# Will this change to a Trainium2 kernel pass its check?

The kernel runs 3 model parts in a row (llama1b, internvit, internlm) on the 8 cores of one Trainium2 chip. It is written with Tile and Bass and kept as a source tree under src/, which a build step joins into one file. The check builds it, runs it in the instruction-level simulator with the race detector on, and compares the outputs with a reference. The source before the change passes.

## The change

~~~diff
--- a/src/common/rank0.py
+++ b/src/common/rank0.py
@@ -2,26 +2,30 @@
 from src.common.rows import first_row
 ENGINES = {rank: 16 if rank < 4 else 8 for rank in range(1, 8)}
 ARRIVALS = sum(ENGINES.values())
-def send(e, name, out, src, tensor, after):
-    g = e.nc.gpsimd
+def send(e, name, out, tensor, blocks, after):
+    g, first = e.nc.gpsimd, 112 - out.shape[1] if out.shape[1] > 16 else 16
+    pairs = [(lambda r, rw=rw, cols=cols: out[r, rw.start - first : rw.stop - first, cols], tensor[rw, cols]) for rw, cols in blocks]
     got, sent = e.gate("got_" + name, [out]), e.gate("sent_" + name, [tensor])
+    arrivals = ARRIVALS * len(pairs)
     e.pool.wait(*after)
     for arm in g.switch_core_id(n=512):
         rank = arm.logical % 8
         if rank:
             to = get_cc_xor_peer_info(arm.logical, rank, node_id_4=arm.node_id_4)
             assert bin(to.peer_dma_mask).count("1") == ENGINES[rank]
-            g.remote_dma(out[rank], src, got.sem, sent.sem, pid=to.peer_pid, routing_id=to.peer_routing_id, dma_engine_mask=to.peer_dma_mask)
-            g.sem_inc(got.sem, ARRIVALS)
+            for dst, src in pairs:
+                g.remote_dma(dst(rank), src, got.sem, sent.sem, pid=to.peer_pid, routing_id=to.peer_routing_id, dma_engine_mask=to.peer_dma_mask)
+            g.sem_inc(got.sem, arrivals)
             if ENGINES[rank] < 16:
-                g.sem_inc(sent.sem, 16 - ENGINES[rank])
+                g.sem_inc(sent.sem, (16 - ENGINES[rank]) * len(pairs))
         else:
-            g.sem_inc(sent.sem, 16)
-    e.at[name, "got"], e.at[name, "sent"] = got.raise_by(ARRIVALS), sent.raise_by(16)
+            g.sem_inc(sent.sem, 16 * len(pairs))
+    e.at[name, "got"], e.at[name, "sent"] = got.raise_by(arrivals), sent.raise_by(16 * len(pairs))
     own = e.gate("own_" + name, [out, tensor])
     e.sp.wait(*after)
-    e.nc.sync.dma_start(out=out[0], in_=src).then_inc(own.sem, 16)
-    e.at[name, "own"] = own.raise_by(16)
+    for dst, src in pairs:
+        e.nc.sync.dma_start(out=dst(0), in_=src).then_inc(own.sem, 16)
+        e.at[name, "own"] = own.raise_by(16)
 def store(e, pid, i, y, spans, **how):
     for lo, hi in spans:
         dst = e.outs[i][128 * (lo - i) : 128 * (hi - i), :].rearrange("(t c r) n -> c t r n", c=8, r=16)
--- a/src/orders.py
+++ b/src/orders.py
@@ -3,9 +3,9 @@
     H4 F5 S4 Q5 D4 R5 A0 T3 H5 M4 E0 S5 D5 T4 B0 V3 M5 V4 X3 T5 X4 W3 V5 W4 X5 W5"""
 HIDDEN = "G0 G1 G2 A1 E1 G3 B1 G4 G5 G6 G7 I0 I1 I2 I3 I4 I5 I6 I7"
 HAND_OVER = "L1 L2 L3 L4 a0 n0 L5 R0 p0 R1 a1 n1 R2 p1 R3"
+LAYER2_START = "Q0 Q1 v0"
 LAYER2 = """
-    Q0 Q1 v0 S0 S1 D0 M0 D1 S2 T0 D2 M1 S3 T1 M2 D3 S4 D4 V0 M3 T2 V1 M4 T3 X0 X1 V2 W0 W1 X2 T4 V3 W2 V4 X3 X4 W3 W4 N0 R4 P0 N1 R5 P1
-    U0 R6 G0 U1 Z0 Y2 Y3 Y0 y0 G1 z0 G2 Y1"""
-LAYER2_END = "G3 G4"
-LAYER3 = "K0 K1 Z1 Z2 J0 J1 O0 O1"
+    S0 S1 D0 M0 D1 S2 T0 D2 M1 S3 T1 M2 D3 S4 D4 V0 M3 T2 V1 M4 T3 X0 X1 V2 W0 W1 X2 T4 V3 W2 V4 X3 X4 W3 W4 N0 R4 P0 N1 R5 P1
+    U0 R6 G0 U1 Z0 Y2 Y3 Y0 y0 G1 z0 G2 Y1 G3 G4"""
+LAYER3 = "K0 Z1 | K1 Z2 | J0 J1 O0 O1"
 
--- a/src/schedule.py
+++ b/src/schedule.py
@@ -7,6 +7,7 @@
 from src.internlm import plan as lm_plan
 from src.internvit import plan as iv_plan
 from src.llama import plan, rotary
+LEFT, RIGHT = slice(0, 1024), slice(1024, 2048)
 FIRST_LOADS = 13
 def start(e):
     loads = [*plan.loads(e.ins), *iv_plan.loads(e.ins), *lm_plan.loads(e.ins)]
@@ -29,16 +30,19 @@
             steps.run_early(e, orders.ATTENTION1 + " " + orders.HIDDEN, pid, start(e))
             steps.run_late(e, orders.HAND_OVER)
         with section(e, "layer2"):
+            steps.run_late(e, orders.LAYER2_START)
+            rank0.send(e, "y0a", y0, a.y0, [(slice(16, 112), LEFT)], [e.at["y0", half, q] for half in range(2) for q in range(2)])
             steps.run_late(e, orders.LAYER2)
-            rank0.send(e, "y0", y0, a.y0[0:112, :], a.y0, [e.at["y0_all"]])
-            steps.run_late(e, orders.LAYER2_END)
+            rank0.send(e, "y0b", y0, a.y0, [(slice(0, 112), RIGHT), (slice(0, 16), LEFT)], [e.at["y0_all"]])
         rank0.store(e, pid, 0, y0, [(t, t + 1) for t in range(6)], max_dma_last_dim=8192)
         with section(e, "layer3"):
-            before, after = orders.LAYER3.split("Z2")
-            steps.run_late(e, before + "Z2")
-            rank0.send(e, "y1", y1, a.y1[0:112, :], a.y1, [e.at["y1", i] for i in range(3)])
-            steps.run_late(e, after)
-            rank0.send(e, "y2", y2, a.y2[16:32, :], a.y2, [e.at["y2", side, q] for side in range(2) for q in range(2)])
+            first, second, last = orders.LAYER3.split("|")
+            steps.run_late(e, first)
+            rank0.send(e, "y1a", y1, a.y1, [(slice(16, 48), LEFT)], [e.at["y1", 0], e.at["y1", 1]])
+            steps.run_late(e, second)
+            rank0.send(e, "y1b", y1, a.y1, [(slice(64, 112), LEFT)], [e.at["y1", 2]])
+            steps.run_late(e, last)
+            rank0.send(e, "y2", y2, a.y2, [(slice(16, 32), slice(0, 2048))], [e.at["y2", side, q] for side in range(2) for q in range(2)])
         rank0.store(e, pid, 1, y1, [(1, 3), (3, 6)])
         rank0.store_last(e, pid, y2)
 
~~~

## Review

The diff rewrites send in src/common/rank0.py into one remote copy per block, with gates named got_, sent_ and own_, and changes no line of store or store_last. This look starts from that hunk: which counts do the store functions wait for, and under which names?

~~~text
$ cat -n src/common/rank0.py | sed -n '1,60p'
1	from concourse.replica_groups import get_cc_xor_peer_info
2	from src.common.rows import first_row
3	ENGINES = {rank: 16 if rank < 4 else 8 for rank in range(1, 8)}
4	ARRIVALS = sum(ENGINES.values())
5	def send(e, name, out, src, tensor, after):
6	    g = e.nc.gpsimd
7	    got, sent = e.gate("got_" + name, [out]), e.gate("sent_" + name, [tensor])
8	    e.pool.wait(*after)
9	    for arm in g.switch_core_id(n=512):
10	        rank = arm.logical % 8
11	        if rank:
12	            to = get_cc_xor_peer_info(arm.logical, rank, node_id_4=arm.node_id_4)
13	            assert bin(to.peer_dma_mask).count("1") == ENGINES[rank]
14	            g.remote_dma(out[rank], src, got.sem, sent.sem, pid=to.peer_pid, routing_id=to.peer_routing_id, dma_engine_mask=to.peer_dma_mask)
15	            g.sem_inc(got.sem, ARRIVALS)
16	            if ENGINES[rank] < 16:
17	                g.sem_inc(sent.sem, 16 - ENGINES[rank])
18	        else:
19	            g.sem_inc(sent.sem, 16)
20	    e.at[name, "got"], e.at[name, "sent"] = got.raise_by(ARRIVALS), sent.raise_by(16)
21	    own = e.gate("own_" + name, [out, tensor])
22	    e.sp.wait(*after)
23	    e.nc.sync.dma_start(out=out[0], in_=src).then_inc(own.sem, 16)
24	    e.at[name, "own"] = own.raise_by(16)
25	def store(e, pid, i, y, spans, **how):
26	    for lo, hi in spans:
27	        dst = e.outs[i][128 * (lo - i) : 128 * (hi - i), :].rearrange("(t c r) n -> c t r n", c=8, r=16)
28	        r = first_row(lo)
29	        src = y[:, r : r + 16 * (hi - lo), :].rearrange("c (t r) n -> c t r n", r=16)
30	        e.nc.sync.dma_start(out=dst, in_=src, cond=pid < 1, **how)
31	def store_last(e, pid, y):
32	    e.nc.sync.dma_start(out=e.outs[2][:, :].rearrange("(c i) n -> c i n", i=16), in_=y[0:6], cond=pid < 1)
~~~

Those lines show no count that store or store_last waits for: lines 25 to 32 only issue the copies, so whatever guards them lies elsewhere, likely in the sections or gates. This look follows the third diffed file, src/schedule.py: how are sections, y0, y1, y2 and the gates made, and what does a.y0 come from?

~~~text
$ cat -n src/schedule.py | sed -n '1,60p'
1	from concourse import mybir
2	from src import orders, steps
3	from src.common import consts, rank0, vectors
4	from src.common.env import Env
5	from src.common.names import BF
6	from src.common.sections import section
7	from src.internlm import plan as lm_plan
8	from src.internvit import plan as iv_plan
9	from src.llama import plan, rotary
10	FIRST_LOADS = 13
11	def start(e):
12	    loads = [*plan.loads(e.ins), *iv_plan.loads(e.ins), *lm_plan.loads(e.ins)]
13	    e.stream.want(*loads[:FIRST_LOADS])
14	    vectors.load_gains(e, ["llama1b_g_a"], e.nc.scalar)
15	    rotary.load(e, 0)
16	    e.nc.scalar.preload_act_table_set(steps.EXP)
17	    rotary.load(e, 1)
18	    consts.fill(e)
19	    rotary.load(e, 2)
20	    return loads[FIRST_LOADS:]
21	def run(tc, ins, outs):
22	    e = Env(tc, ins, outs)
23	    nc, a = tc.nc, e.arena
24	    pid = nc.sync.partition_id()
25	    shapes = ("y0_all", [8, 112, 2048]), ("y1_all", [8, 112, 1024]), ("y2_all", [8, 16, 2048])
26	    y0, y1, y2 = (nc.dram_tensor(name, shape, BF) for name, shape in shapes)
27	    with tc.manual_schedule(engines={mybir.EngineType.SP}):
28	        with section(e, "layer1"):
29	            steps.run_early(e, orders.ATTENTION1 + " " + orders.HIDDEN, pid, start(e))
30	            steps.run_late(e, orders.HAND_OVER)
31	        with section(e, "layer2"):
32	            steps.run_late(e, orders.LAYER2)
33	            rank0.send(e, "y0", y0, a.y0[0:112, :], a.y0, [e.at["y0_all"]])
34	            steps.run_late(e, orders.LAYER2_END)
35	        rank0.store(e, pid, 0, y0, [(t, t + 1) for t in range(6)], max_dma_last_dim=8192)
36	        with section(e, "layer3"):
37	            before, after = orders.LAYER3.split("Z2")
38	            steps.run_late(e, before + "Z2")
39	            rank0.send(e, "y1", y1, a.y1[0:112, :], a.y1, [e.at["y1", i] for i in range(3)])
40	            steps.run_late(e, after)
41	            rank0.send(e, "y2", y2, a.y2[16:32, :], a.y2, [e.at["y2", side, q] for side in range(2) for q in range(2)])
42	        rank0.store(e, pid, 1, y1, [(1, 3), (3, 6)])
43	        rank0.store_last(e, pid, y2)
~~~

Sections are opened through src.common.sections, the gates live in src.common.env and the sources are a.y0, a.y1, a.y2 of e.arena; waits before the stores are not shown yet. From these names: where are first_row, the y tiles and the keys y0, y1, y2 of e.at set and read in src?

~~~text
$ grep -rnE 'first_row|\.at\[|\by0\b|\by1\b|\by2\b|y0_all|\.at\.|def gate|"got"|"sent"|"own"' src
src/llama/tail.py:10:    e.pe.wait(e.at["product", 15])
src/llama/tail.py:16:    e.at["down"], done = share(e, pairs, dst, (e.act, e.dve)[q % 2], free)
src/llama/tail.py:20:        e.at["left", t, q] = down(e, t, q, e.arena.partL[:, t - 1, 512 * q : 512 * q + 512])
src/llama/tail.py:23:    e.exchange.send(f"l{half}", a.recvL[:, lo:hi, :], a.partL[:, lo:hi, :], [a.recvL, a.partL], [e.at["left", hi, q] for q in range(2)], **rows.BY_ROWS)
src/llama/tail.py:25:    e.pool.wait(e.at["columns", 1])
src/llama/tail.py:27:    e.at["y0 clear"] = e.pool.mark(e.nc.gpsimd.memset(e.arena.y0[32:64, 0:1024], 0.0))
src/llama/tail.py:31:    dve.wait(e.at["y0 clear"])
src/llama/tail.py:35:        dve.wait(rows.gather(e, b, [(t, a.recvL[:, t - 1, cols], e.at[f"l{half}", "got"]) for t in ((1, 2), (3, 4, 5))[half]]))
src/llama/tail.py:36:        b.free = e.at["y0", half, q] = dve.mark(nc.vector.tensor_tensor(out=a.y0[rw, cols], in0=b.f[rw, :], in1=a.x1[rw, cols], op=OP.add))
src/llama/tail.py:41:        e.at["right", i, q] = down(e, t, 2 * side + q, dst, [e.at[PIECE_SENT[i], "sent"]])
src/llama/tail.py:44:    after = [e.at["right", hi - 1, q] for q in range(2)] + [e.at["l1", "got"]]
src/llama/tail.py:49:    piece = lambda t, i: (t, a.recvR[:, i, cols], e.at[PIECE_SEND[i], "got"])
src/llama/tail.py:53:    dve.wait(*e.at["normed2", 0], *e.at["normed2", 1])
src/llama/tail.py:54:    b.free = e.at["y0_all"] = dve.mark(nc.vector.tensor_tensor(out=a.y0[0:n, out], in0=b.f[0:n, :], in1=a.x1[0:n, out], op=OP.add))
src/llama/front.py:13:        pe.wait(loaded, e.at["ident"])
src/llama/front.py:15:        dve.wait(turned, e.at["llama1b_g_a"], e.at.get(("qkv", t - 2)))
src/llama/front.py:17:        b.free, e.at["xT", t, h] = scaled(e, out, b.b[:].rearrange("p (k n) -> p k n", n=128), g[:, ks])
src/llama/front.py:22:    e.at["rs", t] = inv_sqrt(e, rs, ss, 1.0 / WIDTH, squared)
src/llama/front.py:28:        pe.wait(e.at["xT", t, k // 8], e.stream.mark["w_q", k // 8])
src/llama/front.py:33:    e.at["qkv", t] = pe.mark(ins)
src/llama/front.py:35:        e.stream.release("w_q", e.at["qkv", t])
src/llama/front.py:36:        e.stream.release("w_kv", e.at["qkv", t])
src/llama/front.py:37:    act.wait(e.at["qkv", t], e.at["rs", t], e.at.get(("turned", t - 2)))
src/llama/front.py:39:    e.at["qk", t] = act.mark(nc.scalar.activation(out=a.qk[:, t % 2], in_=b.f[:, 0:320], func=AF.Copy, scale=rs))
src/llama/front.py:40:    b.free = e.at["v", t] = act.mark(nc.scalar.activation(out=a.v[:, t, 0, 0:64], in_=b.f[:, 320:384], func=AF.Copy, scale=rs))
src/llama/attention.py:6:    softmax.scores(e, C, t, [e.at["heads", t], e.at["mask"]])
src/llama/attention.py:20:    mix.output(e, C, t, view(e.stream.tensor("w_o"), [2, 2048]), part, [e.stream.mark["w_o"]], [e.at.get((f"o{t - 3}", "sent"))])
src/llama/attention.py:22:        e.stream.release("w_o", e.at["1part", t, "pe"])
src/llama/attention.py:24:    after = [e.at["1part", t, q] for q in range(4)]
src/llama/middle.py:10:    gate = e.gate("own", [a.own])
src/llama/middle.py:11:    e.pool.wait(e.at["pick"], e.at["fills"])
src/llama/middle.py:13:    e.at["x1_zero"] = e.pool.mark(nc.gpsimd.memset(a.x1[32:64, :], 0.0))
src/llama/middle.py:15:    e.sp.wait(e.at["fills"])
src/llama/middle.py:17:        r = rows.first_row(t)
src/llama/middle.py:19:        e.at["own"] = gate.raise_by(16)
src/llama/middle.py:23:    e.pe.wait(e.at["pick"])
src/llama/middle.py:24:    dve.wait(e.at["own"], e.at["pick"], e.at["x1_zero"])
src/llama/middle.py:29:        dve.wait(rows.gather(e, b, [(3 * half + s, recv[:, s, cols], e.at[f"o{3 * half + s}", "got"]) for s in range(3)]))
src/llama/middle.py:35:    e.at["rs1", half] = inv_sqrt(e, a.small[rw, 45:46], a.small[rw, 44:45], 1.0 / WIDTH, total, rw)
src/llama/middle.py:38:    e.at["normed1", half] = over_rms(e, e.arena.x1, e.arena.xn, e.arena.small[rw, 45:46], rw, 1024, e.at["rs1", half], [e.at.get(("columns", half - 1))])
(179 lines in all)
~~~

The grep did not reach the definition of first_row nor the stages of y1 and y2, but it pointed to src/llama/tail.py lines 27, 36 and 54 as writers of y0. This look follows e.at keys y0 in the diff: which rows and columns do they write, in what order, and who reads y0 afterward?

~~~text
$ cat -n src/llama/tail.py | sed -n '1,60p'
1	from src.common import rows
2	from src.common.loads import view
3	from src.common.matmul import share
4	from src.common.names import OP
5	from src.llama.middle import ROWS
6	PIECE_SLOT = (0, 1, 2, 3, 0, 0, 1)
7	PIECE_SENT = ("l0", "l0", "l1", "l1", "r0", "r4", "r0")
8	PIECE_SEND = ("r0", "r0", "r2", "r2", "r4", "r5", "r6")
9	def down(e, t, q, dst, free=()):
10	    e.pe.wait(e.at["product", 15])
11	    pairs = []
12	    for j in range(8):
13	        key = ("w_down", j - j % 2)
14	        w = view(e.stream.tensor(key), [2, 2048])[:, j % 2, 512 * q : 512 * q + 512]
15	        pairs.append((e.arena.hid[:, j, 128 * t : 128 * t + 128], w, e.stream.mark[key]))
16	    e.at["down"], done = share(e, pairs, dst, (e.act, e.dve)[q % 2], free)
17	    return done
18	def left(e, t):
19	    for q in range(2):
20	        e.at["left", t, q] = down(e, t, q, e.arena.partL[:, t - 1, 512 * q : 512 * q + 512])
21	def send_left(e, half):
22	    a, (lo, hi) = e.arena, ((0, 2), (2, 5))[half]
23	    e.exchange.send(f"l{half}", a.recvL[:, lo:hi, :], a.partL[:, lo:hi, :], [a.recvL, a.partL], [e.at["left", hi, q] for q in range(2)], **rows.BY_ROWS)
24	def clear(e):
25	    e.pool.wait(e.at["columns", 1])
26	    e.pool.settle()
27	    e.at["y0 clear"] = e.pool.mark(e.nc.gpsimd.memset(e.arena.y0[32:64, 0:1024], 0.0))
28	    e.pool.settle()
29	def sum_left(e, half):
30	    nc, a, dve, rw = e.nc, e.arena, e.dve, ROWS[half]
31	    dve.wait(e.at["y0 clear"])
32	    for q in range(2):
33	        cols = slice(512 * q, 512 * q + 512)
34	        b = e.banks.next(e.pe)
35	        dve.wait(rows.gather(e, b, [(t, a.recvL[:, t - 1, cols], e.at[f"l{half}", "got"]) for t in ((1, 2), (3, 4, 5))[half]]))
36	        b.free = e.at["y0", half, q] = dve.mark(nc.vector.tensor_tensor(out=a.y0[rw, cols], in0=b.f[rw, :], in1=a.x1[rw, cols], op=OP.add))
37	def right(e, i):
38	    t, side = max(i - 1, 0), min(i, 1)
39	    for q in range(2):
40	        dst = e.arena.partL[:, PIECE_SLOT[i], 512 * q : 512 * q + 512]
41	        e.at["right", i, q] = down(e, t, 2 * side + q, dst, [e.at[PIECE_SENT[i], "sent"]])
42	def send_right(e, lo, hi):
43	    a, s = e.arena, PIECE_SLOT[lo]
44	    after = [e.at["right", hi - 1, q] for q in range(2)] + [e.at["l1", "got"]]
45	    e.exchange.send(f"r{lo}", a.recvR[:, lo:hi, :], a.partL[:, s : s + hi - lo, :], [a.recvR, a.partL], after, **rows.BY_ROWS)
46	def sum_right(e, q):
47	    nc, a, dve = e.nc, e.arena, e.dve
48	    cols = slice(512 * (q % 2), 512 * (q % 2) + 512)
49	    piece = lambda t, i: (t, a.recvR[:, i, cols], e.at[PIECE_SEND[i], "got"])
50	    b = e.banks.next(e.pe)
51	    dve.wait(rows.gather(e, b, [piece(0, 0)] if q < 2 else [piece(t, t + 1) for t in range(6)]))
52	    n, out = 16 if q < 2 else 112, slice(512 * q, 512 * q + 512)
53	    dve.wait(*e.at["normed2", 0], *e.at["normed2", 1])
54	    b.free = e.at["y0_all"] = dve.mark(nc.vector.tensor_tensor(out=a.y0[0:n, out], in0=b.f[0:n, :], in1=a.x1[0:n, out], op=OP.add))
~~~

tail.py lines 25 to 36 and 52 to 54 showed y0 rows 32 to 64 cleared, the left half written by ROWS, and rows 0 to 16 of the left half written by line 54 with y0_all. Open hazards: renamed sent and own keys, aliasing of y0 or y1 bytes, gate counts, Pool order. Which src lines define places, gates, ROWS, first_row, and y1 keys?

~~~text
$ grep -rnE '"y0"|"y1"|"y2"|y[012]\b.*= |a\.y[12]|arena\.y[12]|own_|sent_|got_|def (gate|first_row|place|section|raise_by|settle|send|clear|run_late)|^ROWS|"(sent|own)"\]|class ' src
src/llama/tail.py:21:def send_left(e, half):
src/llama/tail.py:24:def clear(e):
src/llama/tail.py:27:    e.at["y0 clear"] = e.pool.mark(e.nc.gpsimd.memset(e.arena.y0[32:64, 0:1024], 0.0))
src/llama/tail.py:36:        b.free = e.at["y0", half, q] = dve.mark(nc.vector.tensor_tensor(out=a.y0[rw, cols], in0=b.f[rw, :], in1=a.x1[rw, cols], op=OP.add))
src/llama/tail.py:41:        e.at["right", i, q] = down(e, t, 2 * side + q, dst, [e.at[PIECE_SENT[i], "sent"]])
src/llama/tail.py:42:def send_right(e, lo, hi):
src/llama/middle.py:7:ROWS = (slice(0, 48), slice(64, 112))
src/llama/middle.py:19:        e.at["own"] = gate.raise_by(16)
src/llama/middle.py:24:    dve.wait(e.at["own"], e.at["pick"], e.at["x1_zero"])
src/llama/hidden.py:19:    sent = [e.at[f"o{t}", "sent"] for t in (3, 4, 5)]
src/internvit/down.py:9:    free = [e.at["r5", "sent"], e.at["r6", "sent"]] if u else [e.at["2values", 4]]
src/internvit/down.py:16:def send(e, lo, hi):
src/internvit/tail.py:14:        b.free = e.at["y1", i] = dve.mark(nc.vector.tensor_tensor(out=a.y1[rw, cols], in0=b.f[rw, :], in1=a.x1b[rw, cols], op=OP.add))
src/internvit/front.py:5:    e.at["normed2", half] = layer_norm(e, e.arena.y0, HALF_ROWS[half], [e.at["y0", half, q] for q in range(2)], [e.at["columns", 1], e.at["y0", half, 1]])
src/internvit/attention.py:11:    softmax.weights(e, C, u, [e.at["r2", "sent"]])
src/internvit/attention.py:21:def send(e, lo, hi):
src/internvit/middle.py:5:ROWS = (slice(0, 32), slice(0, 112))
src/schedule.py:26:    y0, y1, y2 = (nc.dram_tensor(name, shape, BF) for name, shape in shapes)
src/schedule.py:33:            rank0.send(e, "y0", y0, a.y0[0:112, :], a.y0, [e.at["y0_all"]])
src/schedule.py:39:            rank0.send(e, "y1", y1, a.y1[0:112, :], a.y1, [e.at["y1", i] for i in range(3)])
src/schedule.py:41:            rank0.send(e, "y2", y2, a.y2[16:32, :], a.y2, [e.at["y2", side, q] for side in range(2) for q in range(2)])
src/internlm/down.py:5:def clear(e):
src/internlm/config.py:2:ROWS = slice(0, 32)
src/internlm/tail.py:7:        m = rows.gather(e, b, [(1, a.recv4[:, side, cols], e.at[f"d4{side}", "got"])], [(a.ident[0:32, 0:32], a.y1[R, cols])], 32)
src/internlm/tail.py:10:        b.free = e.at["y2", side, q] = lane.mark(lane.copy(a.y2[R, 1024 * side + 512 * q : 1024 * side + 512 * q + 512], b.f[R, :]))
src/internlm/front.py:9:    act.wait(e.at["y1", 0], e.at["turned h31"])
src/internlm/front.py:10:    m = act.mark(nc.scalar.activation(out=a.xn2[R, :], in_=a.y1[R, :], func=AF.Square, accum_out=ss))
src/internlm/front.py:11:    e.at["normed4"] = over_rms(e, a.y1, a.xn2, rs, R, 512, inv_sqrt(e, rs, ss, 1.0 / 1024, m, R), [e.at["turned h31"]])
src/common/rank0.py:5:def send(e, name, out, src, tensor, after):
src/common/rank0.py:7:    got, sent = e.gate("got_" + name, [out]), e.gate("sent_" + name, [tensor])
src/common/rank0.py:20:    e.at[name, "got"], e.at[name, "sent"] = got.raise_by(ARRIVALS), sent.raise_by(16)
src/common/rank0.py:21:    own = e.gate("own_" + name, [out, tensor])
src/common/rank0.py:24:    e.at[name, "own"] = own.raise_by(16)
src/common/config.py:3:class Attention:
src/common/arena.py:3:class Arena:
src/common/sections.py:4:def section(e, name):
src/common/banks.py:2:class Bank:
src/common/banks.py:5:class Banks:
src/common/stream.py:1:class Stream:
src/common/lanes.py:1:class Lane:
(61 lines in all)
~~~

ROWS in src/llama/middle.py line 7 is rows 0 to 48 and 64 to 112, so sum_left also writes rows 0 to 16, and src/internvit/tail.py line 14 writes y1. Places and gates were not shown. This look follows that line: which rows and columns does y1 i cover, against the 16 to 48 and 64 to 112 that the new sends read?

~~~text
$ cat -n src/internvit/tail.py | sed -n '1,30p'
1	from src.common import rows
2	from src.common.names import OP
3	def run(e, i):
4	    nc, a, pe, dve = e.nc, e.arena, e.pe, e.dve
5	    rw, pieces = ((slice(0, 32), [(0, "m0")]), (slice(32, 64), [(1, "m1")]), (slice(64, 112), [(2, "m1"), (3, "m3"), (4, "m3")]))[i]
6	    n = rw.stop
7	    pe.wait(e.at["fold", 1])
8	    for q in range(2):
9	        cols = slice(512 * q, 512 * q + 512)
10	        b = e.banks.next(pe)
11	        base = [(a.ones[32:33, 0:n], a.brow[32:33, cols])]
12	        recv = a.recv2 if i else a.recvM
13	        dve.wait(rows.gather(e, b, [(u + 1, recv[:, u, cols], e.at[name, "got"]) for u, name in pieces], base, n), e.at["x1b", 1])
14	        b.free = e.at["y1", i] = dve.mark(nc.vector.tensor_tensor(out=a.y1[rw, cols], in0=b.f[rw, :], in1=a.x1b[rw, cols], op=OP.add))
~~~

src/internvit/tail.py line 5 answers it: y1 0, 1, 2 write rows 0 to 32, 32 to 64 and 64 to 112, so 16 to 48 needs marks 0 and 1, and 64 to 112 mark 2. From e.arena and e.gate in the diff: where does src/common place y0, y1, y2, and how do gates and raise_by work?

~~~text
$ grep -rnE 'y[012]\b|x1b|[gG]ate|raise_by|recv4|partL|def wait|def settle|def first_row|add_dep|tile_critical|manual' src/common
src/common/rank0.py:7:    got, sent = e.gate("got_" + name, [out]), e.gate("sent_" + name, [tensor])
src/common/rank0.py:20:    e.at[name, "got"], e.at[name, "sent"] = got.raise_by(ARRIVALS), sent.raise_by(16)
src/common/rank0.py:21:    own = e.gate("own_" + name, [out, tensor])
src/common/rank0.py:24:    e.at[name, "own"] = own.raise_by(16)
src/common/sections.py:2:from src.common.lanes import Gate
src/common/sections.py:6:    e.gates.clear()
src/common/sections.py:10:    with e.tc.tile_critical(name=name, done=done):
src/common/sections.py:16:                end = Gate(e.tc, f"{name}_{lane.name}", [] if lane is e.pool else wide)
src/common/sections.py:19:                done[end.raise_by(1)] = end.tensors
src/common/sections.py:20:        for g in e.gates:
src/common/gated.py:2:def product(e, gate, up, silu, out, view, free_silu=(), free_out=()):
src/common/gated.py:4:    (bg, mg), (bu, mu) = gate, up
src/common/stream.py:16:            gate = e.gate(f"load{self.n}", [self.tensors[s]])
src/common/stream.py:19:                    gate = e.gate(f"load{self.n}b", [self.tensors[s]])
src/common/stream.py:20:                e.nc.sync.dma_start(out=out, in_=src).then_inc(gate.sem, 16)
src/common/stream.py:21:                self.mark[key] = self.mark[key, i] = gate.raise_by(16)
src/common/lanes.py:10:    def settle(self):
src/common/lanes.py:12:    def wait(self, *marks):
src/common/lanes.py:19:class Gate:
src/common/lanes.py:22:    def raise_by(self, n):
src/common/rows.py:3:def first_row(t):
src/common/vectors.py:20:        gate = e.gate(name, [e.arena.gains])
src/common/vectors.py:21:        queue.dma_start(out=out, in_=src).then_inc(gate.sem, 16)
src/common/vectors.py:22:        e.at[name] = gate.raise_by(16)
src/common/vectors.py:26:    gate = e.gate("biases", [rows])
src/common/vectors.py:28:        e.nc.scalar.dma_start(out=rows[at : at + n, :], in_=e.ins[name][:].rearrange("(k p) -> k p", p=128)).then_inc(gate.sem, 16)
src/common/vectors.py:29:        e.at["bias_rows"] = gate.raise_by(16)
src/common/env.py:4:from src.common.lanes import Gate, Lane
src/common/env.py:14:        self.gates, self.at = [], {}
src/common/env.py:19:    def gate(self, name, tensors):
src/common/env.py:20:        g = Gate(self.tc, name, tensors)
src/common/env.py:21:        self.gates.append(g)
src/common/places.py:19:    "y0": (TOP + 10784, [128, 2048], BF),
src/common/places.py:50:    "partL": (TOP + 61984, [128, 5, 1024], BF),
src/common/places.py:65:    "x1b": (TOP + 87584, [128, 1024], F32),
src/common/places.py:71:    "y1": (TOP + 91680, [128, 1024], BF),
src/common/places.py:73:    "recv4": (TOP + 53792, [128, 2, 1024], BF),
src/common/places.py:77:    "y2": (TOP + 2592, [128, 2048], BF),
src/common/exchange.py:7:        got, sent = e.gate("got_" + name, tensors[:1]), e.gate("sent_" + name, tensors[1:])
src/common/exchange.py:13:        e.at[name, "got"] = got.raise_by(16)
(48 lines in all)
~~~

The grep put y0 at TOP plus 10784, y1 at TOP plus 91680 and y2 at TOP plus 2592 in src/common/places.py, with the sections closing over e.gates. From those lines: which other tensors overlap those spans of bytes, given that sends of y0 and y1 still read them after later steps start?

~~~text
$ cat -n src/common/places.py | sed -n '1,80p'
1	from math import prod
2	from src.common.names import BF, F32
3	SLOT, SLOTS = 8192, 12
4	TOP = SLOT * SLOTS
5	LATE = (TOP + 96448, TOP + 104640)
6	PLAN = {
7	    "ident": (TOP, [128, 128], BF),
8	    "mask": (TOP + 256, [128, 128], BF),
9	    "pick": (TOP + 512, [128, 208], BF),
10	    "cols": (TOP + 928, [128, 8], F32),
11	    "gains": (TOP + 960, [128, 80], BF),
12	    "z": (TOP + 1312, [128, 2, 4, 65], BF),
13	    "small": (TOP + 2368, [128, 48], F32),
14	    "eps": (TOP + 2560, [128, 1], F32),
15	    "small2": (TOP + 112832, [128, 64], F32),
16	    "ones": (TOP + 113088, [128, 112], BF),
17	    "x1": (TOP + 2592, [128, 2048], F32),
18	    "own": (TOP + 10784, [128, 2048], BF),
19	    "y0": (TOP + 10784, [128, 2048], BF),
20	    "xn": (TOP + 14880, [128, 2048], BF),
21	    "junk": (TOP + 14880, [128, 2048], BF),
22	    "xn2": (TOP + 14880, [128, 1024], BF),
23	    "brow": (TOP + 16928, [33, 1024], BF),
24	    "hs": (TOP + 18976, [128, 2, 16, 48], BF),
25	    "vecrows": (TOP + 18976, [128, 128], BF),
26	    "hs2a": (TOP + 18976, [128, 8, 32], BF),
27	    "hs2b": (TOP + 19488, [128, 8, 48], BF),
28	    "hs3a": (TOP + 20256, [128, 8, 16], BF),
29	    "hs3b": (TOP + 20512, [128, 8, 64], BF),
30	    "hs4": (TOP + 21536, [128, 16, 16], BF),
31	    "hTA": (TOP + 22048, [128, 8, 768], BF),
32	    "silu": (TOP + 34336, [128, 2, 384], F32),
33	    "pT": (TOP + 37408, [128, 2, 6, 4, 128], BF),
34	    "part": (TOP + 49696, [128, 3, 2048], BF),
35	    "recvA": (TOP + 61984, [128, 3, 2048], BF),
36	    "recvB": (TOP + 74272, [128, 3, 2048], BF),
37	    "xT": (TOP + 86560, [128, 2, 16, 128], BF),
38	    "qT": (TOP + 94752, [128, 4, 768], BF),
39	    "kT": (TOP + 100896, [128, 1, 768], BF),
40	    "v": (TOP + 102432, [128, 6, 1, 65], BF),
41	    "qk": (TOP + 103232, [128, 2, 5, 64], F32),
42	    "rot_a": (TOP + 105792, [128, 5, 64], F32),
43	    "rot_b": (TOP + 107072, [128, 5, 64], F32),
44	    "turned": (TOP + 108352, [128, 2, 5, 64], BF),
45	    "trig": (TOP + 109632, [128, 3, 6, 32], BF),
46	    "mix": (TOP + 110784, [128, 2, 4, 64], BF),
47	    "mixT": (TOP + 111808, [128, 2, 2, 128], BF),
48	    "hTB": (TOP + 37408, [128, 8, 768], BF),
49	    "hid": (TOP + 49696, [128, 8, 768], BF),
50	    "partL": (TOP + 61984, [128, 5, 1024], BF),
51	    "recvL": (TOP + 72224, [128, 5, 1024], BF),
52	    "recvR": (TOP + 22048, [128, 7, 1024], BF),
53	    "flat": (TOP + 91680, [128, 1024], BF),
54	    "h2Ta": (TOP + 36384, [128, 8, 256], BF),
55	    "h2Tb": (TOP + 40480, [128, 8, 384], BF),
56	    "v2": (TOP + 46624, [128, 5, 2, 65], BF),
57	    "v2T": (TOP + 47936, [128, 640], BF),
58	    "mix2": (TOP + 47936, [128, 2, 2, 64], BF),
59	    "mix2T": (TOP + 48448, [128, 2, 1, 128], BF),
60	    "q2T": (TOP + 82464, [128, 2, 640], BF),
61	    "k2T": (TOP + 85024, [128, 2, 640], BF),
62	    "p2T": (TOP + 66080, [128, 2, 5, 2, 128], BF),
63	    "part2": (TOP + 36384, [128, 5, 1024], BF),
64	    "recv2": (TOP + 72224, [128, 5, 1024], BF),
65	    "x1b": (TOP + 87584, [128, 1024], F32),
66	    "h3Ta": (TOP + 93728, [128, 8, 128], BF),
67	    "h3Tb": (TOP + 36384, [128, 8, 512], BF),
68	    "hid2": (TOP + 82464, [128, 4, 640], BF),
69	    "recvM": (TOP + 46624, [128, 1, 1024], BF),
70	    "partM": (TOP + 61984, [128, 5, 1024], BF),
71	    "y1": (TOP + 91680, [128, 1024], BF),
72	    "h4T": (TOP + 49696, [128, 8, 256], BF),
73	    "recv4": (TOP + 53792, [128, 2, 1024], BF),
74	    "part4": (TOP + 57888, [128, 2048], BF),
75	    "hid3T": (TOP + 22048, [128, 8, 96], BF),
76	    "silu3": (TOP + 23584, [128, 2, 384], F32),
77	    "y2": (TOP + 2592, [128, 2048], BF),
78	}
79	END = max(at + (4 if dt is F32 else 2) * prod(shape[1:]) for at, shape, dt in PLAN.values())
~~~

Places lines 18 to 77 show y0's 4096 bytes shared with own alone and y1's span shared with flat and xT, so y0 has no later tenant there. The diff puts two copies and sem_inc of 160 inside switch_core_id with n=512. Which lib files define these calls and their limits?

~~~text
$ grep -rnE 'def (remote_dma|switch_core_id|sem_inc)\b|dma_engine_mask|MAX_SEM|max_sem|SEM.*MAX|sem.*<= ?[0-9]+' lib/concourse
(library or docs, not printed)
~~~

The grep pointed to lib/concourse/bass.py lines 510 and 2170 for switch_core_id and printed no definition of remote_dma or sem_inc, so the limit stays open. src/schedule.py calls steps.run_late with the split orders: which functions do the letters Q, v, K, Z, G and Y name, and does splitting a string change what runs?

~~~text
$ cat -n src/steps.py | sed -n '1,80p'
1	from src.common import vectors
2	from src.internlm import down as lm_down
3	from src.internlm import front as lm_front
4	from src.internlm import tail as lm_tail
5	from src.internlm import up as lm_up
6	from src.internvit import attention as iv_attention
7	from src.internvit import down as iv_down
8	from src.internvit import fold as iv_fold
9	from src.internvit import front as iv_front
10	from src.internvit import middle as iv_middle
11	from src.internvit import project as iv_project
12	from src.internvit import tail as iv_tail
13	from src.internvit import up as iv_up
14	from src.llama import attention, front, hidden, middle, rotary, tail
15	EARLY = {
16	    "F": front.columns, "Q": front.project, "R": rotary.products, "H": rotary.heads, "S": attention.scores, "D": attention.maxima,
17	    "M": attention.max_rows, "T": attention.weights, "V": attention.values, "X": attention.columns, "W": attention.output,
18	    "A": middle.residual, "E": middle.scale, "B": middle.spread, "G": lambda e, j: hidden.run(e, 0, j), "I": lambda e, j: hidden.run(e, 1, j),
19	}
20	LATE = {
21	    "L": tail.left, "a": tail.sum_left, "n": iv_front.norm, "p": iv_front.spread, "R": tail.right, "Y": tail.sum_right,
22	    "Q": iv_project.run, "v": iv_project.value_rows, "S": iv_attention.scores, "D": iv_attention.maxima, "M": iv_attention.max_rows,
23	    "T": iv_attention.weights, "V": iv_attention.values, "X": iv_attention.columns, "W": iv_attention.output,
24	    "N": iv_middle.norm, "P": iv_middle.spread, "U": iv_up.run, "G": iv_down.run, "Z": iv_tail.run,
25	    "y": lm_front.norm, "z": lm_front.spread, "K": lm_up.run, "J": lm_down.run, "O": lm_tail.run,
26	}
27	EXP, GELU, SILU = "natural_log_exp_and_others", "gelu_apprx_tanh_and_others", "silu_and_others"
28	def after_early(e, step, pid, held):
29	    if step in ("F0", "F1", "F2"):
30	        rotary.load(e, 3 + int(step[1]))
31	    if step == "F1":
32	        vectors.load_biases(e)
33	        vectors.load_gains(e, [n for n in vectors.GAINS if n != "llama1b_g_a"], e.nc.sync)
34	    elif step == "W0":
35	        middle.own(e, pid)
36	        vectors.turn_biases(e)
37	    elif step == "B0":
38	        e.sp.wait(e.at["h0", "got"])
39	        e.stream.want(*held)
40	    elif step == "W5":
41	        through = [lane.last() for lane in (e.pe, e.act, e.dve, e.pool)]
42	        e.stream.join(12, *through)
43	        e.stream.join(13, *through)
44	    elif step == "I0":
45	        tail.clear(e)
46	        iv_fold.run(e, 0, [e.at["columns", 1]])
47	    elif step == "I4":
48	        iv_fold.run(e, 1, [e.at["fold", 0]])
49	    elif step == "I7":
50	        e.at["hTB free"] = e.pe.last()
51	        e.nc.scalar.preload_act_table_set(EXP)
52	SENDS = {
53	    "L2": lambda e: tail.send_left(e, 0), "L5": lambda e: tail.send_left(e, 1),
54	    "R1": lambda e: tail.send_right(e, 0, 2), "R3": lambda e: tail.send_right(e, 2, 4),
55	    "R4": lambda e: tail.send_right(e, 4, 5), "R5": lambda e: tail.send_right(e, 5, 6), "R6": lambda e: tail.send_right(e, 6, 7),
56	    "W0": lambda e: iv_attention.send(e, 0, 1), "W2": lambda e: iv_attention.send(e, 1, 3), "W4": lambda e: iv_attention.send(e, 3, 5),
57	    "G0": lambda e: iv_down.send(e, 0, 1), "G2": lambda e: iv_down.send(e, 1, 3), "G4": lambda e: iv_down.send(e, 3, 5),
58	}
59	TABLES = {"N1": GELU, "U1": EXP, "y0": SILU}
60	def after_late(e, step):
61	    if step in SENDS:
62	        SENDS[step](e)
63	    if step in TABLES:
64	        e.nc.scalar.preload_act_table_set(TABLES[step])
65	    if step == "L2":
66	        iv_front.ones(e)
67	    elif step == "P0":
68	        e.exchange.credit("part2 free", [e.arena.h3Tb[:]], [e.at[o, "sent"] for o in ("o20", "o21", "o23")])
69	    elif step == "R6":
70	        for j in range(0, 8, 2):
71	            e.stream.release(("w_down", j), e.at["down"], e.at["h31", "got"])
72	        e.exchange.credit("hid free", [e.arena.h4T[:], e.arena.recv4[:]], [e.at["down"]])
73	        lm_down.clear(e)
74	def run_early(e, order, pid, held):
75	    for step in order.split():
76	        EARLY[step[0]](e, int(step[1]))
77	        after_early(e, step, pid, held)
78	def run_late(e, order):
79	    for step in order.split():
80	        LATE[step[0]](e, int(step[1]))
~~~

src/steps.py lines 20 to 26 show Q is iv_project.run, v value_rows, Y sum_right, Z iv_tail.run, K lm_up.run, and run_late goes through the steps of its split string one by one, so splitting keeps the same steps. The renamed gates add semaphores and an earlier remote increment: how does src obtain semaphores, credit peers, and size other switch_core_id arms?

~~~text
$ grep -rnE 'semaphore|self\.sem|credit|critical|barrier|handshake|switch_core_id|remote_dma|sem_inc|wait_ge|arena\.y0|e\.gates|BY_ROWS =|def first_row|return 16' src
src/llama/tail.py:27:    e.at["y0 clear"] = e.pool.mark(e.nc.gpsimd.memset(e.arena.y0[32:64, 0:1024], 0.0))
src/internvit/front.py:5:    e.at["normed2", half] = layer_norm(e, e.arena.y0, HALF_ROWS[half], [e.at["y0", half, q] for q in range(2)], [e.at["columns", 1], e.at["y0", half, 1]])
src/common/rank0.py:9:    for arm in g.switch_core_id(n=512):
src/common/rank0.py:14:            g.remote_dma(out[rank], src, got.sem, sent.sem, pid=to.peer_pid, routing_id=to.peer_routing_id, dma_engine_mask=to.peer_dma_mask)
src/common/rank0.py:15:            g.sem_inc(got.sem, ARRIVALS)
src/common/rank0.py:17:                g.sem_inc(sent.sem, 16 - ENGINES[rank])
src/common/rank0.py:19:            g.sem_inc(sent.sem, 16)
src/common/sections.py:6:    e.gates.clear()
src/common/sections.py:10:    with e.tc.tile_critical(name=name, done=done):
src/common/sections.py:18:                lane.eng.sem_inc(end.sem, 1)
src/common/sections.py:20:        for g in e.gates:
src/common/lanes.py:3:        self.eng, self.name, self.sem, self.count, self.seen = eng, name, tc.alloc_semaphore(name), 0, {}
src/common/lanes.py:5:        ins.then_inc(self.sem, 1)
src/common/lanes.py:7:        return self.sem, self.count
src/common/lanes.py:9:        return self.sem, self.count
src/common/lanes.py:15:                self.eng.wait_ge(*m)
src/common/lanes.py:21:        self.sem, self.count, self.tensors = tc.alloc_semaphore(name), 0, tensors
src/common/lanes.py:24:        return self.sem, self.count
src/common/rows.py:2:BY_ROWS = dict(rearrange="R (S i) t n -> S (R i) t n", i=16)
src/common/rows.py:3:def first_row(t):
src/common/exchange.py:9:        extra = dict(bir_kernel_barrier=ALL) if self.first else {}
src/common/exchange.py:12:        e.nc.gpsimd.remote_dma_broadcast_einops(out, src, remote_sem=got.sem, local_sem=sent.sem, sizes=sizes or None, **kind, **extra)
src/common/exchange.py:14:        e.at[name, "sent"] = sent.raise_by(e.nc.gpsimd.remote_dma_broadcast_local_sem_inc)
src/common/exchange.py:15:    def credit(self, name, buffers, after):
src/common/exchange.py:17:        gate, said = e.gate("credit_" + name, []), e.gate("said_" + name, [])
src/common/exchange.py:20:        e.at[name] = gate.raise_by(word.ins.remote_sem_inc())
src/common/exchange.py:21:        e.at[name, "sent"] = said.raise_by(word.ins.local_sem_inc())
src/steps.py:68:        e.exchange.credit("part2 free", [e.arena.h3Tb[:]], [e.at[o, "sent"] for o in ("o20", "o21", "o23")])
src/steps.py:72:        e.exchange.credit("hid free", [e.arena.h4T[:], e.arena.recv4[:]], [e.at["down"]])
~~~

src/common/lanes.py line 21 shows each Gate allocating its own semaphore, but the printed lines give no arm size limit and no total of semaphores, so those stay open. The orders hunk moves Z1 ahead of K1, and src/steps.py line 4 and 5 name src/internlm modules. What do K0 and K1 share, and can Z1 between them take it?

~~~text
$ cat -n src/internlm/up.py | sed -n '1,40p'
1	from src.common.gated import product
2	from src.common.loads import view
3	from src.common.matmul import chain
4	from src.internlm.config import CORES_WITH_TOKENS as N
5	def run(e, half):
6	    a, banks = e.arena, []
7	    e.pe.wait(e.at["h4", "got"])
8	    for c in ("gate", "up"):
9	        b = e.banks.next(e.pe)
10	        for j in range(4):
11	            at = 512 * half + 128 * j
12	            pairs = [(view(e.stream.tensor(("w3", c, k // 4)), [4, 1024])[:, k % 4, at : at + 128], a.h4T[:, 0:N, 16 * k : 16 * k + 16], e.stream.mark["w3", c, k // 4]) for k in range(16)]
13	            m = chain(e, b.f[:, 96 * j : 96 * j + 96], pairs)
14	        banks.append((b, m))
15	        if half:
16	            for s in range(4):
17	                e.stream.release(("w3", c, s), m)
18	    view3 = lambda x: x.rearrange("p (j n) -> p j n", j=4)
19	    e.at["hid3", half] = product(e, *banks, a.silu3[:, half], a.hid3T[:, 4 * half : 4 * half + 4, :], view3)
~~~

src/internlm/up.py lines 6 to 19 show each K call taking its own two banks and ending in product, with K1 alone releasing w3, so Z1 between K0 and K1 takes nothing of theirs. Semaphore totals and an arm size limit were not shown and stay open. Question for the check: do the split sends pass build, race detector and comparison?

## Verdict

1. The change splits the y0 and y1 sends into blocks, starts some earlier, and moves Z1 before K1.
2. y0: the single copy of rows 0 to 112 waited for y0_all. y0a now reads rows 16 to 112, left half. src/llama/tail.py lines 27 to 36 clear rows 32 to 64, then write the ROWS on DVE before the four y0 marks. Line 54 afterwards writes only rows 0 to 16 of the left half, and the right half; y0b sends both after Y1. The blocks are disjoint and cover 112 rows.
3. y1: src/internvit/tail.py line 5 writes 0 to 32, 32 to 64, 64 to 112. Marks 0 and 1 cover rows 16 to 48; mark 2 covers 64 to 112. Unsent rows matter only if stored; the spans in src/schedule.py line 42 likely start at rows 16 and 64, as first_row's body was not read.
4. Memory: src/common/places.py lines 18 to 77 give y0's bytes otherwise to own alone; y1's other tenants are flat and xT.
5. Counts: ENGINES sums to 3 times 16 plus 4 times 8, 80 per block. got, sent and own scale with the number of blocks, on separate semaphores per Gate (src/common/lanes.py line 21).
6. Order: waits name marks set earlier by run_late; K0 and K1 hold separate banks (src/internlm/up.py).
7. Open: semaphore total, arm size, and remote increments on rank 0 across sections. The weightiest risk, an early read of y0, is closed by step 2.

Forecast: passes.

## The check

~~~text
tile_stack_llama1b_internvit_internlm.py: 51 modules, 1270 lines
Relative error of output 0 in the simulator: 4.035e-03
Relative error of output 1 in the simulator: 5.367e-03
Relative error of output 2 in the simulator: 6.604e-03
1 passed
~~~

## What the pass rests on

The kernel passed, with relative errors of 4.035e-03, 5.367e-03 and 6.604e-03. The narrowest guard seems the mark y1 1 in y1a's wait, since rows 32 to 48 come from Z1 in the same section. Which src lines use flat or the Pool engine, and so could already order or fill those rows before the send?

~~~text
$ grep -rnE '\.flat\b|"flat"|e\.pool\b|gpsimd|self\.pool|lane is' src
src/llama/tail.py:25:    e.pool.wait(e.at["columns", 1])
src/llama/tail.py:26:    e.pool.settle()
src/llama/tail.py:27:    e.at["y0 clear"] = e.pool.mark(e.nc.gpsimd.memset(e.arena.y0[32:64, 0:1024], 0.0))
src/llama/tail.py:28:    e.pool.settle()
src/llama/middle.py:11:    e.pool.wait(e.at["pick"], e.at["fills"])
src/llama/middle.py:12:    e.pool.settle()
src/llama/middle.py:13:    e.at["x1_zero"] = e.pool.mark(nc.gpsimd.memset(a.x1[32:64, :], 0.0))
src/llama/middle.py:14:    e.pool.settle()
src/llama/rotary.py:9:    nc, a, dve, pool = e.nc, e.arena, e.dve, e.pool
src/llama/rotary.py:13:    nc.gpsimd.tensor_tensor(out=rb[:, :, 0:32], in0=qk[:, :, 32:64], in1=sin.broadcast_to([128, 5, 32]), op=OP.mult)
src/llama/rotary.py:14:    e.at["crossed", t] = pool.mark(nc.gpsimd.tensor_tensor(out=rb[:, :, 32:64], in0=qk[:, :, 0:32], in1=sin.broadcast_to([128, 5, 32]), op=OP.mult))
src/internvit/project.py:31:        if lane is e.act:
src/internvit/front.py:11:    nc, a, pool = e.nc, e.arena, e.pool
src/internvit/front.py:15:        e.at["ones2"] = pool.mark(nc.gpsimd.memset(place, value))
src/internvit/fold.py:4:    nc, a, pool = e.nc, e.arena, e.pool
src/internvit/fold.py:6:    gate, row = e.gate(ls, [a.flat, a.brow]), a.brow[32 * i : 32 * i + 1, :]
src/internvit/fold.py:8:    nc.sync.dma_start(out=a.flat[:], in_=e.ins["internvit_" + ls][:].unsqueeze(0).broadcast_to([128, 1024])).then_inc(gate.sem, 16)
src/internvit/fold.py:15:    pool.mark(nc.gpsimd.tensor_tensor(out=w, in0=w, in1=a.flat[:].unsqueeze(1).broadcast_to([128, w.shape[1], 1024]), op=OP.mult))
src/internvit/fold.py:17:    e.at["fold", i] = pool.mark(nc.gpsimd.tensor_tensor(out=row, in0=row, in1=a.flat[32 * i : 32 * i + 1, :], op=OP.mult))
src/internlm/down.py:6:    e.pool.wait(e.at["down"])
src/internlm/down.py:7:    e.pool.settle()
src/internlm/down.py:8:    e.at["part4"] = e.pool.mark(e.nc.gpsimd.memset(e.arena.part4[TOKENS:128, :], 0.0))
src/internlm/down.py:9:    e.pool.settle()
src/common/rank0.py:6:    g, first = e.nc.gpsimd, 112 - out.shape[1] if out.shape[1] > 16 else 16
src/common/rank0.py:10:    e.pool.wait(*after)
src/common/sections.py:16:                end = Gate(e.tc, f"{name}_{lane.name}", [] if lane is e.pool else wide)
src/common/consts.py:4:    nc, a, pool, dve = e.nc, e.arena, e.pool, e.dve
src/common/consts.py:6:    nc.gpsimd.memset(one, 1.0)
src/common/consts.py:7:    pool.wait(pool.mark(nc.gpsimd.memset(low, 0.0)))
src/common/consts.py:8:    nc.gpsimd.affine_select(out=dig, in_=one.rearrange("p (i b) -> p i b", b=8), pattern=[[-1, 16], [-16, 8]], compare_op=OP.is_equal, fill=0.0, base=0, channel_multiplier=1)
src/common/consts.py:9:    pool.wait(pool.mark(nc.gpsimd.affine_select(out=one, in_=one, pattern=[[-1, 128]], compare_op=OP.is_equal, fill=0.0, base=0, channel_multiplier=1)))
src/common/consts.py:10:    e.at["ident"] = pool.mark(nc.gpsimd.tensor_copy(out=a.ident[:], in_=one))
src/common/consts.py:11:    pool.wait(pool.mark(nc.gpsimd.affine_select(out=low, in_=low, pattern=[[-1, 128]], compare_op=OP.is_ge, fill=MASKED, base=0, channel_multiplier=1)))
src/common/consts.py:12:    e.at["mask"] = pool.mark(nc.gpsimd.tensor_copy(out=a.mask[:], in_=low))
src/common/consts.py:13:    nc.gpsimd.memset(a.z[:], 0.0)
src/common/consts.py:14:    nc.gpsimd.memset(a.v[:, :, :, 64:65], 1.0)
src/common/consts.py:15:    pool.wait(pool.mark(nc.gpsimd.memset(a.eps[:], 1e-6)))
src/common/consts.py:16:    pool.mark(nc.gpsimd.memset(a.qT[64:128], 0.0))
src/common/consts.py:17:    pool.wait(pool.mark(nc.gpsimd.memset(a.kT[64:128], 0.0)))
src/common/consts.py:18:    pool.wait(pool.mark(nc.gpsimd.memset(a.kT[64:65], 1.0)))
(53 lines in all)
~~~

The kernel passed, and the after list of y1a holds marks y1 0 and 1. src/common/sections.py line 10 opens each section as a tile_critical with gates closing it. Does the start or end of a section make Pool wait for DVE, which could stand in for a lost mark?

~~~text
$ cat -n src/common/sections.py | sed -n '1,30p'
1	from contextlib import contextmanager
2	from src.common.lanes import Gate
3	@contextmanager
4	def section(e, name):
5	    before = {lane.name: lane.count for lane in e.lanes}
6	    e.gates.clear()
7	    e.stream.touched.clear()
8	    e.arena.touched.clear()
9	    done = {}
10	    with e.tc.tile_critical(name=name, done=done):
11	        yield
12	        placed = [t[:] for t in e.arena.touched.values()]
13	        wide = [*placed, e.banks.tensor[:], *(e.stream.tensors[s][:] for s in sorted(e.stream.touched))]
14	        for lane in e.lanes:
15	            if lane.count > before[lane.name]:
16	                end = Gate(e.tc, f"{name}_{lane.name}", [] if lane is e.pool else wide)
17	                lane.wait((lane.sem, lane.count))
18	                lane.eng.sem_inc(end.sem, 1)
19	                done[end.raise_by(1)] = end.tensors
20	        for g in e.gates:
21	            if all(lane.seen.get(g.sem.num, 0) < g.count for lane in e.lanes):
22	                done[g.sem, g.count] = [t[:] for t in g.tensors]
~~~

The kernel passed, and src/common/lanes.py line 15 issues wait_ge on marks in Lane.wait. The y1a send hands its list of marks to e.pool.wait and e.sp.wait. Does Lane.wait skip marks already seen, so that a later mark of DVE could cover an earlier one?

~~~text
$ cat -n src/common/lanes.py | sed -n '1,30p'
1	class Lane:
2	    def __init__(self, tc, eng, name):
3	        self.eng, self.name, self.sem, self.count, self.seen = eng, name, tc.alloc_semaphore(name), 0, {}
4	    def mark(self, ins):
5	        ins.then_inc(self.sem, 1)
6	        self.count += 1
7	        return self.sem, self.count
8	    def last(self):
9	        return self.sem, self.count
10	    def settle(self):
11	        self.wait(self.last())
12	    def wait(self, *marks):
13	        for m in marks:
14	            if m is not None and self.seen.get(m[0].num, 0) < m[1]:
15	                self.eng.wait_ge(*m)
16	                self.seen[m[0].num] = m[1]
17	    def copy(self, out, in_):
18	        return (self.eng.copy if self.name == "act" else self.eng.tensor_copy)(out=out, in_=in_)
19	class Gate:
20	    def __init__(self, tc, name, tensors):
21	        self.sem, self.count, self.tensors = tc.alloc_semaphore(name), 0, tensors
22	    def raise_by(self, n):
23	        self.count += n
24	        return self.sem, self.count
~~~

Lane.wait in src/common/lanes.py lines 12 to 16 issues a wait for each mark not already covered, and src/internvit/fold.py line 8 loads flat over all 128 partitions at y1's own offset. At a section's end, after Z1, each lane with marks waits only for its own last mark and raises its own gate, in src/common/sections.py lines 14 to 19. With mark y1 1 gone, does y1a send rows 32 to 48 too early?

The mark y1 1 in the after list of y1a makes Pool and SP wait until DVE has written y1 rows 32 to 64 in Z1, inside layer3. Mark y1 0 is set by Z0 in layer2, so without mark 1 the send likely starts at the head of layer3 while PE is in K0. It then reads rows 32 to 48 before Z1 writes them. Those bytes were last written through flat, which has y1's offset, so the run should stop on a read of bytes that are another tensor's.

~~~diff
--- a/src/schedule.py
+++ b/src/schedule.py
@@ -38,7 +38,7 @@
         with section(e, "layer3"):
             first, second, last = orders.LAYER3.split("|")
             steps.run_late(e, first)
-            rank0.send(e, "y1a", y1, a.y1, [(slice(16, 48), LEFT)], [e.at["y1", 0], e.at["y1", 1]])
+            rank0.send(e, "y1a", y1, a.y1, [(slice(16, 48), LEFT)], [e.at["y1", 0]])
             steps.run_late(e, second)
             rank0.send(e, "y1b", y1, a.y1, [(slice(64, 112), LEFT)], [e.at["y1", 2]])
             steps.run_late(e, last)
~~~

A bad read: the simulator likely stops on the y1a copy of y1 rows 16 to 48, reporting bytes uninitialized for y1 or potentially conflicting with flat; otherwise a RaceCondition with the DVE write of Z1.

~~~text
tile_stack_llama1b_internvit_internlm.py: 51 modules, 1270 lines
E   concourse.bass_interp.WorkerFailure: Worker process crashed during simulation: 2 (exit code 1), 3 (exit code 1), 4 (exit code 1), 5 (exit code 1), 6 (exit code 1), 7 (exit code 1), 8 (exit code 1)
E   Worker 2 raised RuntimeError: Attempt to read data for sbuf tensor timed_kernel/y1_172 (id: 84) accessed memory that's potentially conflicting with
E     - timed_kernel/flat_154 (debug: Some(OpDebugInfo(OpDebugInfoData { op_name: None, tensorizer_id: None, filename: Some("tile_stack_llama1b_internvit_internlm.py"), lineno: Some(111), bass_funcname: Some("common_arena__Arena.__init__.<locals>.<lambda>"), kernel_name: Some("test_tile_stack_llama1b_internvit_internlm:timed_kernel"), 
E    [len(self.mem_ids) = 90]
E   caused by RuntimeError: in instruction I-9217: OpDebugInfo(OpDebugInfoData { op_name: None, tensorizer_id: None, filename: Some("tile_stack_llama1b_internvit_internlm.py"), lineno: Some(1171), bass_funcname: Some("common_rank0__send"), kernel_name: Some("test_tile_stack_llama1b_internvit_internlm:timed_kernel"), 
E   (The other workers' errors are in this exception's `raised`, and on stderr.)
1 failed
~~~

## Why

In src/schedule.py, y1a sends y1 rows 16 to 48 after marks y1 0 and y1 1, and y1b sends rows 64 to 112 after mark y1 2. src/internvit/tail.py line 5 assigns those marks rows 0 to 32, 32 to 64 and 64 to 112. With mark y1 1 removed from y1a alone, worker 2 failed in common_rank0__send: its read of y1 met bytes potentially conflicting with flat, which src/common/places.py puts at y1's offset. That run bears out this one mark; the runs do not isolate the y0 waits, the scaled counts in src/common/rank0.py or the placing of Z1 before K1.

In both versions that passed, each y1 send stood behind the marks of the DVE writes covering its rows, and the version lacking one such mark failed.

Read before the verdict: src/common/rank0.py:1-60, src/schedule.py:1-60, src/llama/tail.py:1-60, src/internvit/tail.py:1-30, src/common/places.py:1-80, src/steps.py:1-80, src/internlm/up.py:1-40.
